# Will this change to a Trainium2 kernel pass its check?

The kernel runs 3 model parts in a row (gptneo, yuan, nllbd) on the 8 cores of one Trainium2 chip. It is written with Tile and Bass and kept as a source tree under src/, which a build step joins into one file. The check builds it, runs it in the instruction-level simulator with the race detector on, and compares the outputs with a reference. The source before the change passes.

## The change

~~~diff
--- a/src/nllbd/config.py
+++ b/src/nllbd/config.py
@@ -9,5 +9,6 @@
 QKV_BANKS = (4, 5, 6)
 SELF_BANK, SELF_TURN, SELF_MIX = 7, 2, 3
 CQ_BANK, CROSS_BANKS, CROSS_TURN, CROSS_MIX = 6, (4, 5), (2, 3), 7
+WARM_BANK = 7
 UP_BANKS, DOWN_BANKS, SUM_BANK = (4, 5), (6, 7), 4
 
--- a/src/nllbd/cross.py
+++ b/src/nllbd/cross.py
@@ -1,4 +1,4 @@
-from src.common import soft
+from src.common import soft, warm
 from src.nllbd import mixing
 from src.nllbd.config import CQ_BANK, CROSS_BANKS, CROSS_MIX, CROSS_TURN, MEM_TILES, TILES
 from src.nllbd.self_in import query
@@ -13,6 +13,7 @@
     pe.wait(q)
     s = [k.bank(b)[:, 0:384] for b in CROSS_BANKS]
     ready = [pe.mark(nc.tensor.matmul(out=s[i], lhsT=k.sb("n_q")[:], rhs=k.sb("n_ck")[:, i, :], start=True, stop=True)) for i in range(2)]
+    warm.run(k, CQ_BANK, 10)
     e, p, cv = k.sb("n_e"), k.sb("n_p"), k.sb("n_cv")
     ready = soft.rows(k, s, [e[:, i, :] for i in range(2)], [p[:, i, :] for i in range(2)], k.sb("n_stat")[:, 24:28], ready)
     groups = [([p[:, i, a * 128:a * 128 + 128] for a in range(MEM_TILES)], [cv[:, a, i, :] for a in range(MEM_TILES)]) for i in range(2)]
--- a/src/nllbd/loads.py
+++ b/src/nllbd/loads.py
@@ -10,15 +10,14 @@
 def _whole(k, name, v, n):
     w = k.ins["nllbd_" + v].rearrange("(k p) n -> p k n", p=128)
     return [k.stream.load(name, w[:, t, :], lambda x: x[:, t, :]) for t in range(n)]
-def memory(k, after):
+def first(k, after):
     k.sp.wait(*after)
     _whole(k, "n_mem", "mem", MEM_TILES)
+    _tiled(k, ("ck", "cv", "q", "k", "v"))
+    _line(k, "n_bo", "o")
 def self_weights(k, after):
-    qkv = _tiled(k, ("q", "k", "v"), after)
-    line = _line(k, "n_bo", "o")
-    _tiled(k, ("ck", "cv"))
+    k.sp.wait(*after)
     _whole(k, "n_wo", "w_o", TILES)
-    return qkv, line
 def cross_weights(k, after):
     q, = _tiled(k, ("cq",), after)
     line = _line(k, "n_bco", "co")
--- a/src/nllbd/residual.py
+++ b/src/nllbd/residual.py
@@ -10,7 +10,7 @@
         more = k.sb("y1")[:, 2 * c:2 * c + 2, :].rearrange("p r f -> p (r f)")
         points.append(k.pe.mark(k.nc.tensor.matmul(out=out, lhsT=k.sb("ident")[:], rhs=more, start=False, stop=False, skip_group_check=True)))
     return points
-def add_bias(k, line, landed):
+def add_bias(k, line, landed=None):
     k.pe.wait(landed)
     for c, out in enumerate(banks(k)):
         k.nc.tensor.matmul(out=out, lhsT=k.sb("ones")[:], rhs=k.sb(line)[:, c * 512:c * 512 + 512], start=False, stop=False, skip_group_check=True)
--- a/src/nllbd/rows.py
+++ b/src/nllbd/rows.py
@@ -1,14 +1,16 @@
-from src.common import norm, turn
+from src.common import norm, turn, warm
 from src.common.consts import EPS
 from src.common.vectors import gain
-from src.nllbd.config import TILES, TURN_BANKS
+from src.nllbd.config import TILES, TURN_BANKS, WARM_BANK
 def normed(k, pieces, which, ready):
     xn, h, stat = k.sb("n_xn"), k.sb("n_h"), k.sb("n_stat")
     p = norm.moments(k, pieces, stat, ready)
     halves = norm.centred_halves(k, [xn[:, 0:512], xn[:, 512:1024]], pieces, stat, p, EPS["nllbd"])
+    warm.run(k, WARM_BANK, 16)
     k.pe.wait(*halves)
     low = turn.blocks(k, TURN_BANKS[0], [xn[:, t::TILES] for t in range(4)])
     high = turn.blocks(k, TURN_BANKS[1], [xn[:, t::TILES] for t in range(4, 8)])
+    warm.run(k, WARM_BANK, 5)
     g, b = gain(k, "nllbd_g_" + which), gain(k, "nllbd_b_" + which)
     return turn.scaled_dve(k, TURN_BANKS[0], h, g[:, 0:4], b[:, 0:4], low) + turn.scaled_act(k, TURN_BANKS[1], h[:, 4:8, :], g[:, 4:8], b[:, 4:8], high)
 
--- a/src/nllbd/self_in.py
+++ b/src/nllbd/self_in.py
@@ -4,13 +4,12 @@
 def query(k, source, name, ready):
     k.dve.wait(ready)
     return k.dve.mark(k.nc.vector.tensor_scalar(out=k.sb("n_q")[:], in0=source, scalar1=bias(k, name), scalar2=SCALE, op0=OP.add, op1=OP.mult))
-def run(k, tiles, landed):
+def run(k, tiles):
     nc, pe, act, h = k.nc, k.pe, k.act, k.sb("n_h")
     banks = [k.bank(b)[:, 0:128] for b in QKV_BANKS]
     done = []
     for i, n in enumerate("qkv"):
         w = k.sb("n_w" + n)
-        pe.wait(landed[i])
         for t in range(TILES):
             pe.wait(tiles[t])
             a, b = (h, w) if n == "v" else (w, h)
--- a/src/nllbd/self_mix.py
+++ b/src/nllbd/self_mix.py
@@ -1,6 +1,6 @@
-from src.common import soft
+from src.common import soft, warm
 from src.nllbd import mixing
-from src.nllbd.config import SELF_BANK, SELF_MIX, SELF_TURN
+from src.nllbd.config import QKV_BANKS, SELF_BANK, SELF_MIX, SELF_TURN
 def mask(k):
     k.nc.tensor.matmul(out=k.bank(SELF_BANK)[:, 0:256], lhsT=k.sb("ident")[:], rhs=k.sb("mask")[:], start=True, stop=False)
 def run(k, q, kp, vp):
@@ -8,6 +8,7 @@
     k.pe.wait(q, kp)
     m = k.nc.tensor.matmul(out=s, lhsT=k.sb("n_q")[:], rhs=k.sb("n_kp")[:].rearrange("p h r -> p (h r)"), start=False, stop=True)
     point = k.pe.mark(m)
+    warm.run(k, QKV_BANKS[0], 10)
     pr = [p[:, i, 0:128] for i in range(2)]
     ready = soft.rows(k, [s[:, i * 128:i * 128 + 128] for i in range(2)], [e[:, i, 0:128] for i in range(2)], pr, k.sb("n_stat")[:, 24:28], [point],
                       s.rearrange("p (h r) -> p h r", h=2))
--- a/src/schedule.py
+++ b/src/schedule.py
@@ -1,8 +1,9 @@
-from src.common import consts, vectors
+from src.common import consts, vectors, warm
 from src.common.exchange import Exchange
 from src.common.kernel import Kernel
 from src.gptneo import down, loads as g_loads, norm as g_norm, plan as g_plan, reduce, up
 from src.gptneo.config import TURN_BANKS
+from src.nllbd.config import CQ_BANK, UP_BANKS, WARM_BANK
 from src.nllbd import cross, finish, loads as n_loads, memory, mlp, plan as n_plan, residual, rows, self_in, self_mix
 from src.yuan import keys, loads as y_loads, norm as y_norm, out, plan as y_plan, project, rope, scores, soften, values
 from src.yuan.config import AHEAD, CHUNKS
@@ -26,7 +27,6 @@
         ident = consts.make(k)
         late = vectors.load_late(k)
         k.table("exp")
-        y_loads.out_weights(k)
         spread = vectors.spread_early(k, small, ident, TURN_BANKS[1])
         h = g_norm.run(k, landed, spread, ident)
         k.table("gelu")
@@ -57,8 +57,9 @@
             scored = scores.chunk(k, c, turned[c][0], qt)
             if c % 4 == 3:
                 kept += scores.keep(k, c // 4, scored, cleared)
+        y_loads.out_weights(k)
         landed = [y_loads.cache(k, "v", c, (turned[c][1],)) for c in range(CHUNKS)]
-        n_loads.memory(k, (projected,))
+        n_loads.first(k, (projected, scored))
         normed, diag = soften.rows(k, kept, new)
         weights = soften.columns(k, normed, cleared)
         values.begin(k, v, diag)
@@ -66,29 +67,28 @@
             mixed = values.chunk(k, c, landed[c], weights)
         values.finish(k, 0, mixed)
     x.gather(k.arena.peek("mix")[:, :, 0, :], k.arena.peek("y_mt")[:, 0, :])
-    with k.stage("yuan_mid"):
-        for c in (4, 5):
-            values.chunk(k, c, landed[c], weights)
-        out.run(k, 0)
-    x.gather(k.arena.peek("y1")[0:64], k.arena.peek("y_ys0")[:])
     with k.stage("yuan_late"):
-        for c in (6, 7):
+        for c in range(4, CHUNKS):
             mixed = values.chunk(k, c, landed[c], weights)
         values.finish(k, 1, mixed)
     x.gather(k.arena.peek("mix")[:, :, 1, :], k.arena.peek("y_mt")[:, 1, :])
+    with k.stage("yuan_out_early"):
+        out.run(k, 0)
+    x.gather(k.arena.peek("y1")[0:64], k.arena.peek("y_ys0")[:])
     with k.stage("yuan_out"):
         memory.turned(k)
         residual.begin(k)
         out.run(k, 1)
+        warm.run(k, WARM_BANK, 16)
     x.gather(k.arena.peek("y1")[64:128], k.arena.peek("y_ys1")[:])
     with k.stage("nllbd_self"):
         ready = residual.add_first(k)
-        qkv, line = n_loads.self_weights(k, ready[:1])
+        n_loads.self_weights(k, ready[:1])
         finish.yuan(k)
         tiles = rows.normed(k, residual.banks(k), "a", ready)
         self_mix.mask(k)
-        self_mix.run(k, *self_in.run(k, tiles, qkv))
-        residual.add_bias(k, "n_bo", line)
+        self_mix.run(k, *self_in.run(k, tiles))
+        residual.add_bias(k, "n_bo")
     x.gather(k.arena.peek("mixa")[:], k.arena.peek("n_mt")[:])
     with k.stage("nllbd_memory"):
         memory.projected(k)
@@ -98,6 +98,7 @@
         tiles = rows.normed(k, residual.banks(k), "c", ready)
         cross.run(k, tiles, q)
         residual.add_bias(k, "n_bco", line)
+        warm.run(k, CQ_BANK, 16)
     nc.sync.dma_start(out=outs[0][:, :], in_=k.arena.peek("y0")[:])
     x.gather(k.arena.peek("mixc")[:], k.arena.peek("n_mt")[:])
     with k.stage("nllbd_mlp"):
@@ -105,6 +106,7 @@
         w_up, w_down = n_loads.mlp_weights(k, (come,))
         tiles = rows.normed(k, residual.banks(k), "m", ready)
         mlp.down(k, mlp.up(k, tiles, w_up), w_down)
+        warm.run(k, UP_BANKS[0], 16)
     nc.sync.dma_start(out=outs[1][:, :], in_=k.arena.peek("n_y1")[:])
     x.swap(k.arena.peek("parts1")[:], k.arena.peek("n_part")[:])
     with k.stage("nllbd_sum"):
--- a/src/yuan/config.py
+++ b/src/yuan/config.py
@@ -1,7 +1,7 @@
 TILES = 16
 CHUNKS = 8
 PAIRS = 8
-AHEAD = 5
+AHEAD = 3
 SCALE = 0.088388348
 KEY_BANKS = (0, 1, 2, 3)
 TURN_BANKS = (6, 7)
--- a/src/yuan/loads.py
+++ b/src/yuan/loads.py
@@ -5,7 +5,7 @@
     return [k.stream.load("y_w" + n, k.ins["yuan_w_" + n].rearrange("(p k) n -> p k n", k=TILES), run=512) for n in "qkv"]
 def out_weights(k):
     w = k.ins["yuan_w_o"].rearrange("(k e) n -> e k n", e=128)
-    return k.stream.group("heads", k.nc.gpsimd, [("y_wo", lambda t, j=j: t[:, j, :], w[:, j, :]) for j in range(TILES)])
+    return [k.stream.load("y_wo", w[:, j, :], lambda t: t[:, j, :]) for j in range(TILES)]
 def cache(k, which, c, after):
     source = k.ins[f"yuan_{which}_past"].rearrange("(c n b) h (s r) e -> c (b h s) n (r e)", c=CHUNKS, n=PAIRS, r=4)
     return k.stream.load(f"y_kv{c}", source[c], after=after)
~~~

## Review

The diff moves loads, drops the waits on landed weights in self_in.run and add_bias, and calls warm.run on several banks from src/schedule.py. From the hunks of src/schedule.py: in what order do the stages, the loads and the exchanges stand there before the change?

~~~text
$ cat -n src/schedule.py | sed -n '10,89p'
10	    heads = (None, cols[1], None, None)
11	    return {**g_loads.shards(cols, rows, vec), **y_loads.shards(cols, heads), **n_loads.shards(cols, rows, vec)}
12	def run(tc, ins, outs, stack):
13	    k = Kernel(tc, ins, outs, stack)
14	    nc = tc.nc
15	    consts.place(k.arena)
16	    vectors.place(k.arena)
17	    g_plan.place(k.arena)
18	    y_plan.place(k.arena)
19	    n_plan.place(k.arena)
20	    x = Exchange(k, stack, ["parts0", "y0", "mix", "y1", "mixa", "mixc", "parts1", "y2"], 10)
21	    with k.stage("gptneo"):
22	        landed = g_loads.inputs(k)
23	        ups, downs = g_loads.weights(k)
24	        y_loads.weights(k)
25	        small = vectors.load_early(k)
26	        ident = consts.make(k)
27	        late = vectors.load_late(k)
28	        k.table("exp")
29	        y_loads.out_weights(k)
30	        spread = vectors.spread_early(k, small, ident, TURN_BANKS[1])
31	        h = g_norm.run(k, landed, spread, ident)
32	        k.table("gelu")
33	        hid = up.run(k, h, ups)
34	        k.table("exp")
35	        vectors.spread_late(k, late, TURN_BANKS[0])
36	        down.run(k, hid, downs)
37	    x.swap_rows(k.arena.peek("parts0")[:], k.arena.peek("g_part")[:])
38	    with k.stage("gptneo_sum"):
39	        reduce.run(k)
40	    x.gather_rows(k.arena.peek("y0")[:], k.arena.peek("g_ys")[:])
41	    with k.stage("yuan"):
42	        landed = [y_loads.cache(k, "k", c, ()) for c in range(CHUNKS)]
43	        free, turned = {}, []
44	        for c in range(AHEAD):
45	            turned.append(keys.turn_chunk(k, c, landed[c], free))
46	        tiles, root = y_norm.run(k)
47	        qk, v, projected = project.run(k, tiles, root)
48	        qt, new = rope.run(k, qk)
49	        k.pool.wait(projected)
50	        k.pool.mark(nc.gpsimd.memset(k.sb("y_spad")[:], 0.0))
51	        cleared = k.pool.mark(nc.gpsimd.memset(k.sb("y_blk")[:], 0.0))
52	        memory.clear(k)
53	        kept = []
54	        for c in range(CHUNKS):
55	            if c + AHEAD < CHUNKS:
56	                turned.append(keys.turn_chunk(k, c + AHEAD, landed[c + AHEAD], free))
57	            scored = scores.chunk(k, c, turned[c][0], qt)
58	            if c % 4 == 3:
59	                kept += scores.keep(k, c // 4, scored, cleared)
60	        landed = [y_loads.cache(k, "v", c, (turned[c][1],)) for c in range(CHUNKS)]
61	        n_loads.memory(k, (projected,))
62	        normed, diag = soften.rows(k, kept, new)
63	        weights = soften.columns(k, normed, cleared)
64	        values.begin(k, v, diag)
65	        for c in range(4):
66	            mixed = values.chunk(k, c, landed[c], weights)
67	        values.finish(k, 0, mixed)
68	    x.gather(k.arena.peek("mix")[:, :, 0, :], k.arena.peek("y_mt")[:, 0, :])
69	    with k.stage("yuan_mid"):
70	        for c in (4, 5):
71	            values.chunk(k, c, landed[c], weights)
72	        out.run(k, 0)
73	    x.gather(k.arena.peek("y1")[0:64], k.arena.peek("y_ys0")[:])
74	    with k.stage("yuan_late"):
75	        for c in (6, 7):
76	            mixed = values.chunk(k, c, landed[c], weights)
77	        values.finish(k, 1, mixed)
78	    x.gather(k.arena.peek("mix")[:, :, 1, :], k.arena.peek("y_mt")[:, 1, :])
79	    with k.stage("yuan_out"):
80	        memory.turned(k)
81	        residual.begin(k)
82	        out.run(k, 1)
83	    x.gather(k.arena.peek("y1")[64:128], k.arena.peek("y_ys1")[:])
84	    with k.stage("nllbd_self"):
85	        ready = residual.add_first(k)
86	        qkv, line = n_loads.self_weights(k, ready[:1])
87	        finish.yuan(k)
88	        tiles = rows.normed(k, residual.banks(k), "a", ready)
89	        self_mix.mask(k)
~~~

The stage order was shown: memory.turned, residual.begin and out.run(k, 1) stand at lines 80 to 82, and the diff adds warm.run on WARM_BANK directly after them. From that diff hunk and the warm module named in its import: what does warm.run write, and does it wait?

~~~text
$ cat -n src/common/warm.py | sed -n '1,20p'
1	def run(k, bank, n):
2	    for _ in range(n):
3	        m = k.nc.tensor.matmul(out=k.bank(bank)[:, 0:256], lhsT=k.sb("ident")[:], rhs=k.sb("mask")[:], start=True, stop=True, skip_group_check=True)
4	    k.pe.mark(m)
~~~

The schedule lines also showed memory.clear at line 52, memory.turned at line 80, and values, out and finish calls. From those calls, src/nllbd/memory.py in full: where do its banks, waits and reads stand, and what does memory.projected write?

~~~text
$ grep -rnE . src/nllbd/memory.py
1:from src.common import evac, turn
2:from src.common.vectors import bias
3:from src.common.kinds import FN, OP
4:from src.nllbd.config import CK_BANK, CV_BANK, MEM_BANKS, MEM_TILES, TILES
5:def turned(k):
6:    mem, memt, points = k.sb("n_mem"), k.sb("n_memt"), []
7:    for a in range(MEM_TILES):
8:        p = turn.blocks(k, MEM_BANKS[a], [mem[:, a, t::TILES] for t in range(TILES)])
9:        lane = k.act if a == 1 else k.dve
10:        points.append(evac.copy(k, lane, memt[:, :, a * 128:a * 128 + 128], k.half(MEM_BANKS[a]).rearrange("p (t r) -> p t r", t=TILES), p))
11:    return points
12:def clear(k):
13:    for n in ("n_ck", "n_cv", "n_kp", "n_vp"):
14:        p = k.pool.mark(k.nc.gpsimd.memset(k.sb(n)[:], 0.0))
15:    return p
16:def projected(k):
17:    nc, memt = k.nc, k.sb("n_memt")
18:    out = k.bank(CK_BANK)[:, 0:384]
19:    for t in range(TILES):
20:        m = nc.tensor.matmul(out=out, lhsT=k.sb("n_wck")[:, t, :], rhs=memt[:, t, :], start=t == 0, stop=t == TILES - 1)
21:    p = k.pe.mark(m)
22:    ck, b = k.sb("n_ck"), bias(k, "nllbd_b_ck")
23:    k.dve.wait(p)
24:    k.dve.mark(nc.vector.tensor_scalar(out=ck[0:64, 0, :], in0=out[0:64], scalar1=b[0:64], scalar2=None, op0=OP.add))
25:    k.act.wait(p)
26:    k.act.mark(nc.scalar.activation(out=ck[64:128, 1, :], in_=out[64:128], func=FN.Identity, bias=b[64:128], scale=1.0))
27:    out = k.bank(CV_BANK)[:, 0:384].rearrange("p (a f) -> p a f", a=MEM_TILES)
28:    for a in range(MEM_TILES):
29:        for t in range(TILES):
30:            m = nc.tensor.matmul(out=out[:, a, :], lhsT=memt[:, t, a * 128:a * 128 + 128], rhs=k.sb("n_wcv")[:, t, :],
31:                                 start=a == t == 0, stop=t == TILES - 1, skip_group_check=True)
32:    k.dve.wait(k.pe.mark(m))
33:    for i in range(2):
34:        own = slice(i * 64, i * 64 + 64)
35:        k.dve.mark(nc.vector.tensor_copy(out=k.sb("n_cv")[:, :, i, own], in_=out[:, :, own]))
~~~

The warm.run lines showed no wait: each call overwrites columns 0 to 255 of its bank with start=True, with ident and mask as inputs. memory.turned reads n_mem without a wait of its own and copies MEM_BANKS out. From the bank names printed there and the diff: which numbers do they hold, and where are they used?

~~~text
$ grep -rnE 'BANK|TILES =' src/nllbd
src/nllbd/self_in.py:3:from src.nllbd.config import QKV_BANKS, SCALE, TILES
src/nllbd/self_in.py:9:    banks = [k.bank(b)[:, 0:128] for b in QKV_BANKS]
src/nllbd/self_mix.py:3:from src.nllbd.config import SELF_BANK, SELF_MIX, SELF_TURN
src/nllbd/self_mix.py:5:    k.nc.tensor.matmul(out=k.bank(SELF_BANK)[:, 0:256], lhsT=k.sb("ident")[:], rhs=k.sb("mask")[:], start=True, stop=False)
src/nllbd/self_mix.py:7:    s, e, p = k.bank(SELF_BANK)[:, 0:256], k.sb("n_e"), k.sb("n_p")
src/nllbd/cross.py:3:from src.nllbd.config import CQ_BANK, CROSS_BANKS, CROSS_MIX, CROSS_TURN, MEM_TILES, TILES
src/nllbd/cross.py:7:    out = k.bank(CQ_BANK)[:, 0:128]
src/nllbd/cross.py:14:    s = [k.bank(b)[:, 0:384] for b in CROSS_BANKS]
src/nllbd/config.py:1:TILES = 8
src/nllbd/config.py:2:MEM_TILES = 3
src/nllbd/config.py:5:ROW_BANKS = (0, 1)
src/nllbd/config.py:6:TURN_BANKS = (2, 3)
src/nllbd/config.py:7:MEM_BANKS = (4, 5, 6)
src/nllbd/config.py:8:CK_BANK, CV_BANK = 7, 4
src/nllbd/config.py:9:QKV_BANKS = (4, 5, 6)
src/nllbd/config.py:10:SELF_BANK, SELF_TURN, SELF_MIX = 7, 2, 3
src/nllbd/config.py:11:CQ_BANK, CROSS_BANKS, CROSS_TURN, CROSS_MIX = 6, (4, 5), (2, 3), 7
src/nllbd/config.py:12:UP_BANKS, DOWN_BANKS, SUM_BANK = (4, 5), (6, 7), 4
src/nllbd/mlp.py:4:from src.nllbd.config import DOWN_BANKS, HIDDEN, TILES, UP_BANKS
src/nllbd/mlp.py:10:        out = k.bank(UP_BANKS[m // 2])[:, m % 2 * 128:m % 2 * 128 + 128]
src/nllbd/mlp.py:17:                source, bj = k.bank(UP_BANKS[m // 2])[:, j % 2 * 128:j % 2 * 128 + 128], b[:, j:j + 1]
src/nllbd/mlp.py:27:    for c, bank in enumerate(DOWN_BANKS):
src/nllbd/rows.py:4:from src.nllbd.config import TILES, TURN_BANKS
src/nllbd/rows.py:10:    low = turn.blocks(k, TURN_BANKS[0], [xn[:, t::TILES] for t in range(4)])
src/nllbd/rows.py:11:    high = turn.blocks(k, TURN_BANKS[1], [xn[:, t::TILES] for t in range(4, 8)])
src/nllbd/rows.py:13:    return turn.scaled_dve(k, TURN_BANKS[0], h, g[:, 0:4], b[:, 0:4], low) + turn.scaled_act(k, TURN_BANKS[1], h[:, 4:8, :], g[:, 4:8], b[:, 4:8], high)
src/nllbd/memory.py:4:from src.nllbd.config import CK_BANK, CV_BANK, MEM_BANKS, MEM_TILES, TILES
src/nllbd/memory.py:8:        p = turn.blocks(k, MEM_BANKS[a], [mem[:, a, t::TILES] for t in range(TILES)])
src/nllbd/memory.py:10:        points.append(evac.copy(k, lane, memt[:, :, a * 128:a * 128 + 128], k.half(MEM_BANKS[a]).rearrange("p (t r) -> p t r", t=TILES), p))
src/nllbd/memory.py:18:    out = k.bank(CK_BANK)[:, 0:384]
src/nllbd/memory.py:27:    out = k.bank(CV_BANK)[:, 0:384].rearrange("p (a f) -> p a f", a=MEM_TILES)
src/nllbd/finish.py:3:from src.nllbd.config import SUM_BANK
src/nllbd/finish.py:9:    total = k.bank(SUM_BANK)[:, 0:128]
src/nllbd/residual.py:1:from src.nllbd.config import ROW_BANKS, TILES
src/nllbd/residual.py:3:    return [k.bank(b) for b in ROW_BANKS]
~~~

src/schedule.py lines 13 to 20 showed a Kernel object, an arena and an Exchange, while memory.py used k.sb, k.bank, k.half and mark. From those names: does Kernel leave dependencies to Tile?

~~~text
$ cat -n src/common/kernel.py | sed -n '1,80p'
1	from contextlib import contextmanager
2	from src.common.arena import Arena
3	from src.common.banks import Banks
4	from src.common.lane import Lane
5	from src.common.stream import Stream
6	class Kernel:
7	    def __init__(self, tc, ins, outs, stack):
8	        nc = tc.nc
9	        self.tc, self.nc, self.ins, self.outs = tc, nc, ins, outs
10	        self.arena, self.banks = Arena(nc, stack), Banks(nc)
11	        self.sb, self.bank, self.half = self.arena.__getitem__, self.banks.floats, self.banks.halves
12	        self.pe, self.act = Lane(tc, "pe", nc.tensor), Lane(tc, "act", nc.scalar)
13	        self.dve, self.pool = Lane(tc, "dve", nc.vector), Lane(tc, "pool", nc.gpsimd)
14	        self.sp = Lane(tc, "sp", nc.sync)
15	        self.lanes = [self.pe, self.act, self.dve, self.pool, self.sp]
16	        self.section, self.done = 0, None
17	        self.stream = Stream(self)
18	        self.tables = {"exp": "natural_log_exp_and_others", "gelu": "gelu_apprx_tanh_and_others"}
19	    def lists(self, point, *tensors):
20	        self.done.setdefault((point.sem, point.value), []).extend(t[:] for t in tensors)
21	    def ends(self, point, *names):
22	        self.named.update(names)
23	        self.lists(point, *(self.arena.peek(n) for n in names))
24	    def table(self, which):
25	        self.nc.scalar.preload_act_table_set(self.tables[which])
26	    @contextmanager
27	    def stage(self, name):
28	        self.section += 1
29	        self.done, self.named = {}, set()
30	        for lane in self.lanes:
31	            lane.restart(self.section)
32	        self.stream.restart()
33	        self.arena.used.clear()
34	        self.banks.used.clear()
35	        with self.tc.tile_critical(name=name, done=self.done):
36	            yield
37	            last = [(lane.sem, lane.count) for lane in self.lanes if lane.count]
38	            used = [self.arena.peek(n) for n in sorted(self.arena.used - self.named)] + [self.banks.banks[i] for i in sorted(self.banks.used)]
39	            for key in last:
40	                self.done.setdefault(key, []).extend(t[:] for t in used)
~~~

The diff moves memory loads to n_loads.first and places the out weights on k.stream.load, so the addresses decide. From n_plan.place in src/schedule.py line 19: at what offsets do the tiles of its plan lie?

~~~text
$ grep -rnE . src/nllbd/plan.py
1:from src.common.kinds import BF, F32
2:KB = 1024
3:def place(arena):
4:    arena.plan("keys", 0, *((f"n_w{n}", [128, 8, 128], BF) for n in ("q", "k", "v", "cq", "ck", "cv")), ("n_wo", [128, 8, 1024], BF),
5:               ("n_wco", [128, 8, 1024], BF), ("n_up", [128, 8, 512], BF), ("n_down", [128, 4, 1024], BF), ("n_bo", [1, 1024], BF), ("n_bco", [1, 1024], BF))
6:    arena.plan("near", 0, ("n_mem", [128, 3, 1024], BF), ("n_memt", [128, 8, 384], BF), ("n_ck", [128, 2, 384], BF), ("n_cv", [128, 3, 2, 128], BF),
7:               ("n_kp", [128, 2, 128], BF), ("n_vp", [128, 2, 128], BF))
8:    arena.plan("flow", 0, ("n_xn", [128, 1024], BF), ("n_h", [128, 8, 128], BF), ("n_q", [128, 128], BF), ("n_e", [128, 2, 384], F32), ("n_p", [128, 2, 384], BF),
9:               ("n_pt", [128, 6, 128], BF), ("n_mt", [128, 128], BF), ("n_hid", [128, 4, 128], BF), ("n_part", [128, 8, 128], BF), ("n_ys", [128, 128], BF),
10:               ("n_out", [128, 1024], BF), ("n_y1", [128, 2048], BF), ("n_stat", [128, 32], F32))
11:    arena.plan("mail", 16 * KB, ("mixa", [128, 8, 128], BF), ("mixc", [128, 8, 128], BF), ("parts1", [128, 8, 128], BF), ("y2", [128, 8, 128], BF))
~~~

The plan puts n_wq to n_down in region keys from offset 0 and n_mem in region near; banks 4, 5, 6 are MEM_BANKS and bank 7 is CK_BANK and the warm bank. From arena.plan: which other tiles lie in keys and near, and where?

~~~text
$ grep -rnE 'plan\(|BF\)|F32\)|region|KB' src/yuan/plan.py
3:KB = 1024
5:    arena.plan("flow", 0, *((f"y_kv{c}", [128, PAIRS, 512], BF) for c in range(CHUNKS)))
6:    arena.plan("keys", 0, ("y_kt", [128, 64, 4, 128], BF))
7:    arena.plan("near", 0, *((f"y_w{n}", [128, 16, 256], BF) for n in "qkvo"))
8:    arena.plan("work", 0, ("y_h", [128, 16, 128], BF), ("y_qk", [128, 4, 2, 64], F32), ("y_t1", [128, 4, 2, 64], F32), ("y_t2", [128, 4, 2, 64], F32),
9:               ("y_rot", [128, 4, 2, 64], BF), ("y_qt", [128, 64, 2, 2], BF), ("y_dg", [128, 2, 128], BF), ("y_pe", [128, 4, 2, 32], F32),
10:               ("y_pn", [128, 4, 2, 2, 32], BF), ("y_mt", [128, 2, 128], BF), ("y_vnew", [128, 2, 128], BF))
11:    arena.plan("work", 0, ("y_spad", [128, 4, 128], F32), ("y_blk", [128, 64, 4, 4], BF), ("y_ys0", [64, 256], BF), ("y_ys1", [64, 256], BF))
12:    arena.plan("work", 6 * KB, ("y_sq1", [128, 1024], BF), ("y_sq2", [128, 1024], BF))
13:    arena.plan("fixed", 7 * KB - 64, ("y_stat", [128, 16], F32))
14:    arena.plan("mail", 8 * KB, ("mix", [128, 8, 2, 128], BF), ("y1", [128, 8, 256], BF))
~~~

Kernel lines 19 to 40 showed that a stage hands (semaphore, value) points with tensors to tile_critical. From k.stream.load in the diff: when do its transfers count, which name do they list, and on which queue do they wait?

~~~text
$ grep -rnE . src/common/stream.py
1:from src.common.lane import Point
2:RING = 12
3:class Stream:
4:    def __init__(self, k):
5:        self.k = k
6:        self.sems = [k.tc.alloc_semaphore(f"load{i}") for i in range(RING)]
7:        self.groups = {}
8:        self.turn = 0
9:        self.restart()
10:    def restart(self):
11:        self.counts = [0] * RING
12:    def load(self, name, source, part=None, after=(), run=None):
13:        k, slot = self.k, self.turn % RING
14:        self.turn += 1
15:        sem = self.sems[slot]
16:        if self.counts[slot]:
17:            k.sp.wait(Point(sem, self.counts[slot], k.section))
18:        k.sp.wait(*after)
19:        tensor = k.arena.peek(name)
20:        k.nc.sync.dma_start(out=part(tensor) if part else tensor[:], in_=source, max_dma_last_dim=run).then_inc(sem, 16)
21:        self.counts[slot] += 16
22:        point = Point(sem, self.counts[slot], k.section)
23:        k.lists(point, tensor)
24:        return point
25:    def group(self, label, engine, loads):
26:        k, tensors = self.k, {}
27:        sem = self.groups[label] = k.tc.alloc_semaphore(label)
28:        for name, part, source in loads:
29:            t = tensors.setdefault(name, k.arena.peek(name))
30:            engine.dma_start(out=part(t), in_=source).then_inc(sem, 16)
31:        point = Point(sem, 16 * len(loads), k.section)
32:        k.lists(point, *tensors.values())
33:        return point
~~~

Kernel lines 12 and 13 showed that pe, act and dve are Lane objects and line 11 that sb goes through Arena. From pe.wait(landed) with landed=None in the diff: how does Lane.wait treat it, and does a None raise?

~~~text
$ grep -rnE . src/common/lane.py
1:from typing import NamedTuple
2:class Point(NamedTuple):
3:    sem: object
4:    value: int
5:    section: int
6:class Lane:
7:    def __init__(self, tc, name, engine):
8:        self.engine, self.sem = engine, tc.alloc_semaphore(name)
9:        self.section, self.count, self.seen = 0, 0, {}
10:    def restart(self, section):
11:        self.section, self.count, self.seen = section, 0, {}
12:    def mark(self, instruction):
13:        instruction.then_inc(self.sem, 1)
14:        self.count += 1
15:        return Point(self.sem, self.count, self.section)
16:    def wait(self, *points):
17:        for p in points:
18:            if p is not None and p.section == self.section and self.seen.get(p.sem.num, 0) < p.value:
19:                self.engine.wait_ge(p.sem, p.value)
20:                self.seen[p.sem.num] = p.value
~~~

In keys, y_kt has 64*4*128*2 = 65536 bytes from 0, so the early n_w loads land on it: hazard one, closed if scored covers its readers. Lane.wait skips None and points of other sections. Hazard two is warm on bank 7 against CK_BANK. From the memory.projected hunk: is there a stage border between it and rows.normed?

~~~text
$ cat -n src/schedule.py | sed -n '84,125p'
84	    with k.stage("nllbd_self"):
85	        ready = residual.add_first(k)
86	        qkv, line = n_loads.self_weights(k, ready[:1])
87	        finish.yuan(k)
88	        tiles = rows.normed(k, residual.banks(k), "a", ready)
89	        self_mix.mask(k)
90	        self_mix.run(k, *self_in.run(k, tiles, qkv))
91	        residual.add_bias(k, "n_bo", line)
92	    x.gather(k.arena.peek("mixa")[:], k.arena.peek("n_mt")[:])
93	    with k.stage("nllbd_memory"):
94	        memory.projected(k)
95	    with k.stage("nllbd_cross"):
96	        come, ready = residual.add_projected(k, "mixa", "n_wo")
97	        q, line = n_loads.cross_weights(k, (come,))
98	        tiles = rows.normed(k, residual.banks(k), "c", ready)
99	        cross.run(k, tiles, q)
100	        residual.add_bias(k, "n_bco", line)
101	    nc.sync.dma_start(out=outs[0][:, :], in_=k.arena.peek("y0")[:])
102	    x.gather(k.arena.peek("mixc")[:], k.arena.peek("n_mt")[:])
103	    with k.stage("nllbd_mlp"):
104	        come, ready = residual.add_projected(k, "mixc", "n_wco")
105	        w_up, w_down = n_loads.mlp_weights(k, (come,))
106	        tiles = rows.normed(k, residual.banks(k), "m", ready)
107	        mlp.down(k, mlp.up(k, tiles, w_up), w_down)
108	    nc.sync.dma_start(out=outs[1][:, :], in_=k.arena.peek("n_y1")[:])
109	    x.swap(k.arena.peek("parts1")[:], k.arena.peek("n_part")[:])
110	    with k.stage("nllbd_sum"):
111	        finish.add_up(k)
112	    x.gather(k.arena.peek("y2")[:], k.arena.peek("n_ys")[:])
113	    with k.stage("nllbd_out"):
114	        finish.out(k)
115	    nc.sync.dma_start(out=outs[2][:, :], in_=k.arena.peek("n_out")[:])
~~~

Lane.wait takes single points and y_kt fills keys up to 64 KB. From the diff's scored, AHEAD and out.run: which bank numbers does src/yuan use, and what does scores.chunk return?

~~~text
$ grep -rnE 'BANKS? ?=|BANK, |BANKS\[|free|def chunk|def turn_chunk|return |y_kt|k\.bank\(|k\.half\(|AHEAD' src/yuan
src/yuan/norm.py:9:    low = turn.blocks(k, TURN_BANKS[0], [x[:, t::TILES] for t in range(8)])
src/yuan/norm.py:10:    high = turn.blocks(k, TURN_BANKS[1], [x[:, t::TILES] for t in range(8, 16)])
src/yuan/norm.py:18:    tiles = turn.scaled_dve(k, TURN_BANKS[0], h, g[:, 0:8], None, low) + turn.scaled_act(k, TURN_BANKS[1], h[:, 8:16, :], g[:, 8:16], None, high)
src/yuan/norm.py:19:    return tiles, root
src/yuan/config.py:4:AHEAD = 5
src/yuan/config.py:6:KEY_BANKS = (0, 1, 2, 3)
src/yuan/config.py:7:TURN_BANKS = (6, 7)
src/yuan/config.py:8:QK_BANK, V_BANK, Q_BANK = 4, 5, 6
src/yuan/config.py:9:SCORE_BANKS = (4, 5)
src/yuan/config.py:10:FOLD_BANK, BACK_BANK = 6, 7
src/yuan/config.py:11:MIX_BANKS = (0, 1)
src/yuan/config.py:12:OUT_BANKS = (2, 3)
src/yuan/values.py:5:    return k.bank(MIX_BANKS[half])[:, 0:128].rearrange("e (n b h) -> e n b h", b=2, h=2)
src/yuan/values.py:13:def chunk(k, c, landed, weights):
src/yuan/values.py:23:    return p
src/yuan/values.py:26:    return evac.copy(k, k.dve, out, bank(k, half), ready)
src/yuan/project.py:2:from src.yuan.config import QK_BANK, TILES, V_BANK
src/yuan/project.py:6:    out = [k.bank(QK_BANK)[:, 0:256], k.bank(QK_BANK)[:, 256:512], k.bank(V_BANK)[:, 0:256]]
src/yuan/project.py:14:    qk = act.mark(nc.scalar.activation(out=k.sb("y_qk")[:].rearrange("p a b c -> p (a b c)"), in_=k.bank(QK_BANK), func=FN.Copy, scale=r))
src/yuan/project.py:17:    return qk, v, done
src/yuan/rope.py:14:    q = turn.blocks(k, Q_BANK, [rot[:, i].rearrange("p a b -> p (a b)") for i in range(2)])
src/yuan/rope.py:16:    pq = k.half(Q_BANK)[:, 0:256].rearrange("e (h n b) -> e h n b", h=2, b=2)
src/yuan/rope.py:23:    return qt, new
src/yuan/plan.py:6:    arena.plan("keys", 0, ("y_kt", [128, 64, 4, 128], BF))
src/yuan/soften.py:3:from src.yuan.config import BACK_BANK, FOLD_BANK, SCALE
src/yuan/soften.py:6:    s = k.bank(FOLD_BANK)[:, 0:256].rearrange("p (a h s) -> p a h s", a=4, h=2)
src/yuan/soften.py:31:    return p, d
src/yuan/soften.py:35:    back = turn.blocks(k, BACK_BANK, [pn[:, a].rearrange("p b h s -> p (b h s)") for a in range(4)])
src/yuan/soften.py:36:    source = k.half(BACK_BANK)[:, 0:512].rearrange("p (a n b) -> p b a n", a=4, b=2)
src/yuan/soften.py:42:    return points
src/yuan/scores.py:5:    return k.bank(SCORE_BANKS[half]).rearrange("p (n a q) -> p n a q", a=4, q=4)
src/yuan/scores.py:6:def chunk(k, c, keys, queries):
src/yuan/scores.py:7:    nc, kt, qt, out = k.nc, k.sb("y_kt"), k.sb("y_qt"), bank(k, c // HALF)
src/yuan/scores.py:16:        k.ends(p, "y_kt")
src/yuan/scores.py:17:    return p
src/yuan/scores.py:27:    return points
src/yuan/loads.py:3:    return {"yuan_w_q": cols, "yuan_w_k": cols, "yuan_w_v": cols, "yuan_w_o": cols, "yuan_k_past": heads, "yuan_v_past": heads}
src/yuan/loads.py:5:    return [k.stream.load("y_w" + n, k.ins["yuan_w_" + n].rearrange("(p k) n -> p k n", k=TILES), run=512) for n in "qkv"]
src/yuan/loads.py:8:    return k.stream.group("heads", k.nc.gpsimd, [("y_wo", lambda t, j=j: t[:, j, :], w[:, j, :]) for j in range(TILES)])
src/yuan/loads.py:11:    return k.stream.load(f"y_kv{c}", source[c], after=after)
(47 lines in all)
~~~

Lines 93 and 95 put memory.projected and rows.normed in separate stages. src/yuan holds OUT_BANKS (2, 3) and MIX_BANKS (0, 1), and scores.py line 17 returns one point p. AHEAD falls from 5 to 3: what does keys.py wait for before it reuses a bank?

~~~text
$ grep -rnE . src/yuan/keys.py
1:from src.common import evac, turn
2:from src.yuan.config import KEY_BANKS, PAIRS
3:EMPTIES = "DADAD"
4:def turn_chunk(k, c, landed, free):
5:    kv, kt = k.sb(f"y_kv{c}"), k.sb("y_kt")
6:    k.pe.wait(landed)
7:    points = []
8:    for j, bank in enumerate(KEY_BANKS):
9:        k.pe.wait(free.get(bank))
10:        read = turn.blocks(k, bank, [kv[:, 2 * j + i, a * 128:a * 128 + 128] for i in range(2) for a in range(4)])
11:        lane = k.dve if EMPTIES[(c * len(KEY_BANKS) + j) % 5] == "D" else k.act
12:        n = c * PAIRS + 2 * j
13:        free[bank] = evac.copy(k, lane, kt[:, n:n + 2].rearrange("p n a s -> p (n a s)"), k.half(bank), read)
14:        points.append(free[bank])
15:    k.ends(read, f"y_kv{c}")
16:    return points, read
~~~

keys.py lines 9 to 13 wait for the last copy out of each key bank before its reuse, independently of AHEAD, so the smaller lead opens no overwrite. Open by direct reading: how Tile treats the listed ends across stages, and the PSUM readers in mlp.py and out.py. Does the changed kernel pass?

## Verdict

1. The change loads n_wck, n_wcv, n_wq, n_wk, n_wv and n_bo in stage yuan, streams y_wo there, moves value chunks 4 and 5 into yuan_late and out.run(k, 0) into a new stage yuan_out_early after it, sets AHEAD to 3 and adds warm.run matmuls. 2. y_kt fills keys bytes 0 to 65536, so the early weights land on it. Previously the loads stood in the later stage nllbd_self behind the wait on ready[:1], a PE point after the last chunk in PE order; now k.sp.wait takes scored, the point p of scores.py line 17, after the last chunk in PE order. n_mem in near waits for projected, as before; y_wo lies at 24 to 32 KB of near, above n_vp, which ends at 16 KB. 3. self_in and add_bias lose waits, but the loads belong to an earlier stage; Stream.load lists point and tensor for tile_critical, and Lane.wait skips None. How Tile uses that list was not read. 4. Within a stage, a stream slot is reused only after its previous count (stream.py lines 16 to 17); the counts restart at each stage. 5. Warm uses bank 7. memory.turned uses 4, 5, 6; OUT_BANKS are 2, 3; memory.projected uses 7 in its own stage before nllbd_cross. In nllbd_self warm precedes mask on PE. Banks 4 and 6 in self_mix and cross follow pe.wait on q. The readers of bank 4 in mlp.py were not fully read and stay open; they likely precede down. 6. keys.py line 9 waits on free per bank for any AHEAD. 7. The heaviest risk, early weights over y_kt, is ordered by scored. The remaining open points weigh little, so a pass is likely.

Forecast: passes.

## The check

~~~text
tile_stack_gptneo_yuan_nllbd.py: 47 modules, 1067 lines
Relative error of output 0 in the simulator: 2.825e-03
Relative error of output 1 in the simulator: 4.175e-03
Relative error of output 2 in the simulator: 6.456e-03
1 passed
~~~

## What the pass rests on

The changed kernel passed, which does not name the guard. The printed lines make scored the new order between y_kt and the early weights: n_bo starts after 12 + 16 + 16 + 8 + 8 = 60 KB, inside chunk 7 of y_kt, at 56 to 64 KB. Does the kernel still pass without scored?

In src/schedule.py the wait on scored in n_loads.first guards the last read of y_kt. The v cache loads ahead on the sync queue wait for turned[7][1], which comes after scores.chunk of chunks 0 to 3 on PE, so the n_w tiles in the first 12 KB are likely still ordered. n_bo lies at 60 KB, in chunk 7, whose copies into y_kt are not waited for by turned[7][1] and whose read by scores.chunk comes later. Without scored, nothing read orders the n_bo load with either, and the kernel should fail with a data race or a bad read.

~~~diff
--- a/src/schedule.py
+++ b/src/schedule.py
@@ -59,7 +59,7 @@
                 kept += scores.keep(k, c // 4, scored, cleared)
         y_loads.out_weights(k)
         landed = [y_loads.cache(k, "v", c, (turned[c][1],)) for c in range(CHUNKS)]
-        n_loads.first(k, (projected, scored))
+        n_loads.first(k, (projected,))
         normed, diag = soften.rows(k, kept, new)
         weights = soften.columns(k, normed, cleared)
         values.begin(k, v, diag)
~~~

The race detector likely reports a RaceCondition between the n_bo load and an access to y_kt of chunk 7; the outputs are likely not reached.

~~~text
tile_stack_gptneo_yuan_nllbd.py: 47 modules, 1067 lines
E   concourse.bass_interp.WorkerRaceCondition: Worker process crashed during simulation: 1 (exit code 1), 2 (exit code 1), 3 (exit code 1), 4 (exit code 1), 5 (exit code 1), 6 (exit code 1), 7 (exit code 1), 8 (exit code 1)
E   Worker 1 raised bass_rust.RaceCondition: Single-core race (core 0)
E   WRITE(timed_kernel/n_bo_168) without proper synchronization with prior op READ(timed_kernel/y_kt_133) which is PE instruction #758, but this WRITE is only synchronized with PE instructions through #645. The current op is SDMA packets on HWDGE queue of SP (qSPDynamicHW) engines 0 (#61 on engine 0).
E   Prior Instruction I-1365 :  PE Matmult out=[dt.float32@bank5_set+448:[[512, 128], [1, 4]]] in=[dt.bfloat16@timed_kernel/y_qt_143_set+240:[[256, 128], [1, 4]], dt.bfloat16@timed_kernel/y_kt_133_set+30720:[[32768, 128], [1, 128]]] start_tensor_calc=False stop_tensor_calc=False tile_size=(128, 128) tile_position=(0, 0)  layer=timed_kernel
E   Current Instruction I-1456 :  SP DMACopy wait:S[load1]>=80 out=[dt.bfloat16@timed_kernel/n_bo_168_set:[[1024, 1], [1, 1024]]] in=[dt.bfloat16@nllbd_b_o_set:[[1024, 1], [1, 1024]]] queue=qSPDynamicHW mode=Copy oob_is_err=True cce_op=AluOpType.bypass single_packet=False ant_dge_precooked=True  update:S[load1]+=16 layer=timed_kernel
E   Prior READ AP: PhysicalAccessPattern(ap=[[32768, 128], [1, 128]], offset=30720, dtype=dt.bfloat16, dynamic_ap_info=None, memref='timed_kernel/y_kt_133', memsetref='timed_kernel/y_kt_133_set', shape_register=None, bass_ap=None)
E   Current WRITE AP: PhysicalAccessPattern(ap=[[1024, 1], [1, 1024]], offset=0, dtype=dt.bfloat16, dynamic_ap_info=None, memref='timed_kernel/n_bo_168', memsetref='timed_kernel/n_bo_168_set', shape_register=None, bass_ap=None)
E   Shadow view of prior READ:1302
E   Shadow view of current WRITE:1724
E   Prior Instruction Traceback:
E     File "test_sim_stack_gptneo_yuan_nllbd.py", line 1161, in test_tile_stack_gptneo_yuan_nllbd
E       _rtest()
E     File "test_sim_stack_gptneo_yuan_nllbd.py", line 867, in test_tile_stack_gptneo_yuan_nllbd
E       _ret = tile_stack_gptneo_yuan_nllbd_kernel(tc, ins, outs)
E     File "src/main.py:9, in tile_stack_gptneo_yuan_nllbd_kernel
E       schedule__run(tc, ins, outs, stack)
E     File "src/schedule.py:57, in schedule__run
E       scored = yuan_scores__chunk(k, c, turned[c][0], qt)
E     File "src/yuan/scores.py:12, in yuan_scores__chunk
E       m = nc.tensor.matmul(out=out[:, c % yuan_scores__HALF * yuan_config__PAIRS + n, a, :], lhsT=kt[:, c * yuan_config__PAIRS + n, a, :],
E   Current Instruction Traceback:
E     File "test_sim_stack_gptneo_yuan_nllbd.py", line 1161, in test_tile_stack_gptneo_yuan_nllbd
E       _rtest()
E     File "test_sim_stack_gptneo_yuan_nllbd.py", line 867, in test_tile_stack_gptneo_yuan_nllbd
E       _ret = tile_stack_gptneo_yuan_nllbd_kernel(tc, ins, outs)
E     File "src/main.py:9, in tile_stack_gptneo_yuan_nllbd_kernel
E       schedule__run(tc, ins, outs, stack)
E     File "src/schedule.py:62, in schedule__run
E       nllbd_loads__first(k, (projected,))
E     File "src/nllbd/loads.py:17, in nllbd_loads__first
E       nllbd_loads___line(k, "n_bo", "o")
E     File "src/nllbd/loads.py:9, in nllbd_loads___line
E       return k.stream.load(name, k.ins["nllbd_b_" + v].rearrange("(a n) -> a n", a=1))
E     File "src/common/stream.py:20, in load
E       k.nc.sync.dma_start(out=part(tensor) if part else tensor[:], in_=source, max_dma_last_dim=run).then_inc(sem, 16)
E   caused by RuntimeError: in instruction I-1456: OpDebugInfo(OpDebugInfoData { op_name: None, tensorizer_id: None, filename: Some("tile_stack_gptneo_yuan_nllbd.py"), lineno: Some(120), bass_funcname: Some("common_stream__Stream.load"), kernel_name: Some("test_tile_stack_gptneo_yuan_nllbd:timed_kernel"), 
E   (The other workers' errors are in this exception's `raised`, and on stderr.)
1 failed
~~~

## Why

In src/schedule.py the changed kernel starts the n_bo load inside stage yuan, while n_bo lies at 60 KB of region keys, in the 64 KB that y_kt fills. n_loads.first puts k.sp.wait on scored, the point that src/yuan/scores.py returns for the last chunk, ahead of this load on the sync queue. With that wait the check passed. With scored alone removed, it failed with a RaceCondition: the n_bo write was synchronized with PE instructions only through #645, while the y_kt read was #758. The runs do not isolate the warm.run banks, the dropped landing waits or AHEAD = 3.

The load of n_bo over y_kt held when it stood in the later stage nllbd_self or, within stage yuan, behind the wait on scored, and failed in stage yuan without that wait.

Read before the verdict: src/schedule.py:10-89, src/common/warm.py:1-20, src/common/kernel.py:1-80, src/schedule.py:84-125.
